# Will this change to a Trainium2 kernel pass its check?

The kernel runs 3 model parts in a row (loftr, wavlm, wan) on the 8 cores of one Trainium2 chip. It is written with Tile and Bass and kept as a source tree under src/, which a build step joins into one file. The check builds it, runs it in the instruction-level simulator with the race detector on, and compares the outputs with a reference. The source before the change passes.

## The change

~~~diff
--- a/src/common/direct.py
+++ b/src/common/direct.py
@@ -7,22 +7,23 @@
     return get_dma_mask_from_physical(physical(arm, src), physical(arm, dst))
 def arrivals(arm, rank, targets):
     return sum(bin(engines(arm, s, rank)).count("1") for s in range(8) if rank in targets(s))
-def send_all(tc, cc, parcels, targets, acquire):
-    got, sent = cc.sems
+def send_all(tc, cc, parcels, targets, outs):
+    *slots, sent = cc.sems
     for arm in tc.SwitchCoreId([mybir.EngineType.Pool], n=NODE):
         rank = arm.logical % 8
         count = 0
-        for to in targets(rank):
-            pa = PhysicalAddress.from_phys(physical(arm, to), node_id=0)
-            mask = engines(arm, rank, to)
-            for dst, src in parcels(rank):
+        for got, (dst, src) in zip(slots, parcels(rank)):
+            for to in targets(rank):
+                pa = PhysicalAddress.from_phys(physical(arm, to), node_id=0)
+                mask = engines(arm, rank, to)
                 cc.remote_dma(dst, src, remote_sem=got, local_sem=sent, pid=pa.pnc, routing_id=pa.rid, dma_engine_mask=mask)
                 count += bin(mask).count("1")
         if count:
             cc.wait_inc(sent, count, acquire_for_writing=[src for _, src in parcels(rank)], block_collective=True)
         else:
-            cc.wait_entry_barrier(synchronizes=acquire)
-        total = arrivals(arm, rank, targets) * len(parcels(rank))
-        if total:
-            cc.wait_inc(got, total, acquire=acquire)
+            cc.wait_entry_barrier(synchronizes=outs)
+        total = arrivals(arm, rank, targets)
+        for got, out in zip(slots, outs):
+            if total:
+                cc.wait_inc(got, total, acquire=[out])
 
--- a/src/common/exchange.py
+++ b/src/common/exchange.py
@@ -47,9 +47,9 @@
         with ExitStack() as stack:
             if self.last is not None:
                 stack.enter_context(tc.issue_after(self.last))
-            self._take(2, stream)
+            self._take(len(outs) + 1, stream)
             cc = stack.enter_context(tc.collective(
-                replica_groups=ALL, shared_outs=outs, sems=2, stream=stream, alternate_barrier_sems=True))
+                replica_groups=ALL, shared_outs=outs, sems=len(outs) + 1, stream=stream, alternate_barrier_sems=True))
             send_all(tc, cc, parcels, targets, outs)
     def finish(self):
         for stream in list(self.open):
--- a/src/common/ffn.py
+++ b/src/common/ffn.py
@@ -39,20 +39,17 @@
         if n % CHUNK == CHUNK - 1:
             act.holds(dst, at=act.n)
             dve.holds(dst, at=dve.n)
-def fold(h, k, *, parts, bias, banks):
-    nc, pe = h.nc, h.pe
-    counts = []
-    for b, bank in enumerate(banks):
-        nc.tensor.matmul(
-            bank[:, 0:384], lhsT=bias, rhs=k["pick64"][0 : bias.shape[0], b * 6 : b * 6 + 6, :], start=True, stop=False,
-            skip_group_check=True,
-        )
-        for c in range(2):
-            for r in range(8):
-                ins = nc.tensor.matmul(
-                    bank[:, c * 192 : c * 192 + 192], lhsT=k["ident"][:, :], rhs=parts[2 * b + c][:, r, :, :], start=False,
-                    stop=r == 7, skip_group_check=True,
-                )
-        counts.append(pe.up(ins))
-    return counts
+def fold(h, k, *, parts, bias, bank, first=0):
+    nc = h.nc
+    nc.tensor.matmul(
+        bank[:, 0:384], lhsT=bias, rhs=k["pick64"][0 : bias.shape[0], first : first + 6, :], start=True, stop=False,
+        skip_group_check=True,
+    )
+    for c, part in enumerate(parts):
+        for r in range(8):
+            ins = nc.tensor.matmul(
+                bank[:, c * 192 : c * 192 + 192], lhsT=k["ident"][:, :], rhs=part[:, r, :, :], start=False, stop=r == 7,
+                skip_group_check=True,
+            )
+    return h.pe.up(ins)
 
--- a/src/schedule.py
+++ b/src/schedule.py
@@ -124,13 +124,14 @@
         y0.store(nc.sync, outs[0][8 * NA :, :], NA, NB)
         y1.store(nc.sync, outs[1][:, :])
     wan.keep_warm(h, k, 10)
-    wan.clear_rows(h, n)
     wan.feed_forward(h, k, n)
     x.scatter(*((flat(n[f"n_parts{c}"]), flat(n[f"n_part{c}"])) for c in range(4)))
     wan.finish(h, k, n)
-    x.direct([n["n_yall"][:, :, :]], lambda rank: [(n["n_yall"][:, rank, :], n["n_ynat"][:, :])], lambda rank: [0], "root")
+    yall = [n[f"n_yall{b}"] for b in range(2)]
+    x.direct([y[:, :, :] for y in yall], lambda rank: [(y[:, rank, :], n[f"n_ynat{b}"][:, :]) for b, y in enumerate(yall)],
+             lambda rank: [0], "root")
     x.finish()
-    for half in range(2):
-        dst = outs[2][:, half * 768 : half * 768 + 768].rearrange("(r p) f -> p r f", p=NA)
-        (nc.sync, nc.scalar)[half].dma_start(out=dst, in_=n["n_yall"][half * 64 : half * 64 + 64, :, :])
+    for b, y in enumerate(yall):
+        dst = outs[2][:, b * 768 : b * 768 + 768].rearrange("(r p) f -> p r f", p=NA)
+        (nc.sync, nc.scalar)[b].dma_start(out=dst, in_=y[:, :, :])
 
--- a/src/wan/close.py
+++ b/src/wan/close.py
@@ -11,15 +11,18 @@
     )
 def finish(h, k, t):
     nc, pe, act, dve = h.nc, h.pe, h.act, h.dve
-    done = ffn.fold(h, k, parts=[t[f"n_parts{c}"] for c in range(4)], bias=t["n_bias"][:, 3, :], banks=h.bank[0:2])
-    have = gated(h, t, banks=h.bank[0:2], done=done, gate=GATE2, base=lambda b: t["n_x3"][:, 6 * b : 6 * b + 6, :], out="n_x2")
-    view = h.bank[2][:, 0:384].bitcast(BF16)
+    parts = [t[f"n_parts{c}"] for c in range(4)]
     for b in range(2):
-        act.wait(dve, have[b])
-        pe.wait(act, act.up(nc.scalar.copy(t["n_y"][:, 6 * b : 6 * b + 6, :], t["n_x2"][:, 6 * b : 6 * b + 6, :])))
+        bank, turned = h.bank[b], h.bank[2 + b]
+        done = ffn.fold(h, k, parts=parts[2 * b : 2 * b + 2], bias=t["n_bias"][:, 3, :], bank=bank, first=6 * b)
+        cols = slice(6 * b, 6 * b + 6)
+        (have,) = gated(h, t, banks=[bank], done=[done], gate=GATE2 + 6 * b, base=lambda _, c=cols: t["n_x3"][:, c, :], out="n_x2", at=6 * b)
+        act.wait(dve, have)
+        pe.wait(act, act.up(nc.scalar.copy(t["n_y"][:, cols, :], t["n_x2"][:, cols, :])))
+        view = turned[0:N, 0:384].bitcast(BF16)
         for i in range(6):
-            out = view[b * N : b * N + N, i * 128 : i * 128 + 128]
-            ins = nc.tensor.transpose(out, t["n_y"][:, 6 * b + i, :], k["ident"][:, :])
-    act.wait(pe, pe.up(ins))
-    act.up(nc.scalar.copy(t["n_ynat"][:, :], view))
+            ins = nc.tensor.transpose(view[:, i * 128 : i * 128 + 128], t["n_y"][:, 6 * b + i, :], k["ident"][:, :])
+        act.wait(pe, pe.up(ins))
+        act.up(nc.scalar.copy(t[f"n_ynat{b}"][:, :], view))
+        act.holds(t[f"n_ynat{b}"], at=act.n)
 
--- a/src/wan/layer.py
+++ b/src/wan/layer.py
@@ -86,10 +86,6 @@
     with h.section("wan_zeros"):
         h.pool.up(h.nc.gpsimd.memset(t["n_q2p"][:, :, 1:3, :], 0.0))
         h.pool.holds(t["n_q2p"])
-def clear_rows(h, t):
-    with h.section("wan_clear"):
-        h.pool.up(h.nc.gpsimd.memset(t["n_yall"][:, :, :], 0.0))
-        h.pool.holds(t["n_yall"])
 def token_stages(h, k, t, w):
     with h.section("wan_tokens"):
         x2b = tokens.output(h, k, t, w["w_y"][:, :, :])
@@ -107,6 +103,11 @@
         bias = k["vecs2"][:, B_UP : B_UP + 5]
         x = _names(t, *(f"hg{c}" for c in range(4)))
         have = ffn.up(h, x=x, w=t["n_wup"], bias=bias, hid=t["n_hid"], tiles=UP_TILES, rows=UP_ROWS, banks=h.bank)
+        h.pool.wait(h.act, have[0])
+        for b in range(2):
+            ins = h.nc.gpsimd.memset(t[f"n_yall{b}"][:, :, :], 0.0)
+        h.pool.up(ins)
+        h.pool.holds(*_names(t, "yall0", "yall1"))
         part = _names(t, *(f"part{c}" for c in range(4)))
         ffn.down(h, hid=t["n_hid"], w=t["n_wdown"], part=part, tiles=UP_TILES, rows=UP_ROWS, banks=h.bank, have=have, reuse=UP_TILES)
         h.pe.holds(*x, *_names(t, "wup", "wdown", "hid"), *h.bank)
@@ -115,7 +116,7 @@
 def finish(h, k, t):
     with h.section("wan_finish"):
         close.finish(h, k, t)
-        h.pe.holds(*_names(t, "parts0", "parts1", "parts2", "parts3", "bias", "y"), k["pick64"], k["ident"], *h.bank[0:3])
-        h.act.holds(*_names(t, "x2", "y", "ynat"), *h.bank[0:3])
-        h.dve.holds(*_names(t, "x2", "x3", "mods"), *h.bank[0:3])
+        h.pe.holds(*_names(t, "parts0", "parts1", "parts2", "parts3", "bias", "y"), k["pick64"], k["ident"], *h.bank[0:4])
+        h.act.holds(*_names(t, "x2", "y"), *h.bank[0:4])
+        h.dve.holds(*_names(t, "x2", "x3", "mods"), *h.bank[0:4])
 
--- a/src/wan/plan.py
+++ b/src/wan/plan.py
@@ -67,7 +67,9 @@
     ("n_rs", [128, 64], F32, "AC", 22528),
     ("n_hid", [112, 5, 512], BF16, "WM", 18432),
     ("n_y", [128, 12, 64], BF16, "AC", 0),
-    ("n_ynat", [128, 768], BF16, "AC", 3072),
-    ("n_yall", [128, 8, 768], BF16, "WM", 0),
+    ("n_ynat0", [64, 768], BF16, "AC", 3072),
+    ("n_ynat1", [64, 768], BF16, "AC", 4608),
+    ("n_yall0", [64, 8, 768], BF16, "WM", 0),
+    ("n_yall1", [64, 8, 768], BF16, "AC", 6144),
 ]
 
--- a/src/wan/tokens.py
+++ b/src/wan/tokens.py
@@ -8,11 +8,11 @@
     return bank[:, 0 : 6 * n].rearrange("p (k n) -> p k n", n=n)
 def quarters(t, name):
     return lambda k: t[f"n_w{name}{k // 3}"][:, k % 3, :]
-def gated(h, t, *, banks, done, gate, base, out):
+def gated(h, t, *, banks, done, gate, base, out, at=0):
     nc, dve = h.nc, h.dve
     counts = []
     for b, bank in enumerate(banks):
-        cols = slice(6 * b, 6 * b + 6)
+        cols = slice(at + 6 * b, at + 6 * b + 6)
         dve.wait(h.pe, done[b])
         dve.then(nc.vector.tensor_tensor(
             t[out][:, cols, :], tiles(bank), t["n_mods"][:, gate + 6 * b : gate + 6 * b + 6].unsqueeze(2).to_broadcast([128, 6, N]), ALU.mult))
--- a/src/wavlm/close.py
+++ b/src/wavlm/close.py
@@ -30,7 +30,7 @@
 def finish(h, k, t):
     nc, pe, act, dve = h.nc, h.pe, h.act, h.dve
     bank = h.bank[2]
-    (done,) = ffn.fold(h, k, parts=[t["w_parts0"], t["w_parts1"]], bias=t["w_bias"][:, 4, :], banks=[bank])
+    done = ffn.fold(h, k, parts=[t["w_parts0"], t["w_parts1"]], bias=t["w_bias"][:, 4, :], bank=bank)
     dve.wait(pe, done)
     x2 = dve.up(nc.vector.tensor_tensor(
         t["w_x2"][:, :, :], bank[:, 0:384].rearrange("p (k n) -> p k n", n=N), t["w_n"][:, :, :], ALU.add))
~~~

## Review

The diff moves n_yall1 to AC at offset 6144 and n_ynat1 to AC at 4608, and memsets both n_yall tiles during feed_forward. From the src/wan/plan.py hunk: which other tiles lie in AC and WM, at which offsets, and do their bytes overlap the new tiles?

~~~text
$ cat -n src/wan/plan.py | sed -n '1,75p'
1	from src.common.arena import BF16, F32
2	ROWS = [
3	    ("n_wmod", [128, 12, 1152], BF16, "W1", 36864),
4	    *((f"n_wo{q}", [128, 3, 1536], BF16, "W1", 9216 * q) for q in range(4)),
5	    *((f"n_wcq{q}", [128, 3, 1536], BF16, "W1", 36864 + 9216 * q) for q in range(4)),
6	    *((f"n_wco{q}", [128, 3, 1536], BF16, "W2", 9216 * q) for q in range(4)),
7	    ("n_wup", [128, 12, 560], BF16, "W1", 0),
8	    ("n_wdown", [112, 5, 1536], BF16, "W1", 13440),
9	    *((f"n_hg{c}", [128, 8, 3, 64], BF16, "W1", 36864 + 3072 * c) for c in range(4)),
10	    *((f"n_part{c}", [128, 8, 3, 64], BF16, "W1", 49152 + 3072 * c) for c in range(4)),
11	    *((f"n_parts{c}", [128, 8, 3, 64], BF16, "W1", 61440 + 3072 * c) for c in range(4)),
12	    ("n_raw", [128, 12, 3, 256], BF16, "W1", 0),
13	    ("n_wckv", [128, 12, 384], BF16, "WM", 18432),
14	    ("n_wf", [128, 6, 6, 128], BF16, "WF", 0),
15	    ("n_mem", [128, 2, 1536], BF16, "W2", 36864),
16	    ("n_memT", [128, 12, 256], BF16, "W2", 27648),
17	    ("n_junk", [128, 1536], BF16, "AC", 33472),
18	    ("n_junk32", [128, 2, 3, 128], F32, "W2", 30720),
19	    ("n_kvs2", [128, 2, 2, 192], BF16, "W1", 18432),
20	    ("n_kv2g", [128, 2, 2, 8, 192], BF16, "WM", 0),
21	    ("n_k2T", [128, 12, 256], BF16, "WM", 12288),
22	    ("n_modg", [128, 72], F32, "CK", 15456),
23	    ("n_mods", [128, 72], F32, "CK", 15744),
24	    ("n_sc", [128, 12], BF16, "CK", 16032),
25	    ("n_mod0", [128, 12], BF16, "CK", 16064),
26	    ("n_bslot", [128, 8], F32, "CK", 16096),
27	    ("n_btmp", [128, 6], F32, "CK", 16320),
28	    ("n_msend", [128, 9], F32, "CK", 16160),
29	    ("n_gg", [128, 12], F32, "CK", 16224),
30	    ("n_r2", [128, 2], F32, "CK", 16288),
31	    ("n_bias", [12, 4, 128], BF16, "CK", 7264),
32	    ("n_bckv", [1, 384], BF16, "CK", 5152),
33	    ("n_wn", [128, 6, 64], BF16, "AC", 29888),
34	    ("n_ng", [128, 8, 6, 64], BF16, "W2", 18432),
35	    ("n_csn", [128, 12, 64], BF16, "W1", 64512),
36	    ("n_dup", [128, 12, 128], BF16, "W2", 24576),
37	    ("n_cs", [128, 2, 768], BF16, "WM", 24576),
38	    ("n_kq", [128, 1792], BF16, "AC", 0),
39	    ("n_rot", [128, 1792], BF16, "AC", 3584),
40	    ("n_sqr", [128, 2, 512], BF16, "AC", 7168),
41	    ("n_t1", [128, 2, 512], BF16, "AC", 9216),
42	    ("n_t2", [128, 2, 512], BF16, "AC", 33472),
43	    ("n_rk", [128, 512], F32, "AC", 11264),
44	    ("n_p", [128, 3, 512], BF16, "AC", 13312),
45	    ("n_v", [128, 4, 256], BF16, "AC", 16384),
46	    ("n_pT", [128, 4, 768], BF16, "WM", 18432),
47	    ("n_srow", [1, 1024], BF16, "AC", 25280),
48	    ("n_sg", [8, 1024], BF16, "AC", 31424),
49	    ("n_neg", [128, 6], F32, "AC", 23296),
50	    ("n_tot", [128, 6], F32, "AC", 23328),
51	    ("n_rq", [128, 6], F32, "AC", 23360),
52	    ("n_send", [128, 8, 2, 64], BF16, "AC", 18432),
53	    ("n_recv", [128, 8, 2, 64], BF16, "AC", 20480),
54	    ("n_mixB", [128, 4, 64], BF16, "AC", 22784),
55	    ("n_x2", [128, 12, 64], F32, "W2", 36864),
56	    ("n_x2b", [128, 12, 64], BF16, "W2", 39936),
57	    ("n_x3", [128, 12, 64], F32, "W2", 41472),
58	    ("n_x3b", [128, 12, 64], BF16, "W2", 44544),
59	    ("n_q2p", [128, 6, 4, 64], BF16, "AC", 0),
60	    ("n_p2", [128, 6, 256], BF16, "AC", 3072),
61	    ("n_pT2", [128, 12, 128], BF16, "AC", 6144),
62	    ("n_cmix", [128, 12, 64], BF16, "AC", 9216),
63	    ("n_c", [128, 12, 64], F32, "AC", 10752),
64	    ("n_sq", [128, 12, 64], BF16, "AC", 13824),
65	    ("n_n", [128, 12, 64], BF16, "AC", 15360),
66	    *((f"n_h3{c}", [128, 3, 64], BF16, "AC", 16896 + 384 * c) for c in range(4)),
67	    ("n_rs", [128, 64], F32, "AC", 22528),
68	    ("n_hid", [112, 5, 512], BF16, "WM", 18432),
69	    ("n_y", [128, 12, 64], BF16, "AC", 0),
70	    ("n_ynat", [128, 768], BF16, "AC", 3072),
71	    ("n_yall", [128, 8, 768], BF16, "WM", 0),
72	]
~~~

The src/wan/plan.py hunk puts n_yall1 at AC 6144 with 8*768*2 = 12288 bytes, so up to 18432: by the offsets listed, on its 64 partitions it covers, among others, n_pT2, n_cmix, n_c, n_sq, n_n and n_h30 to n_h33 (16896 plus 4*384). n_yall0 shares WM 0 to 12288 with n_kv2g. Hazards: the memset against late readers of those tiles, tile release order, per-slot semaphore counts, pool blocking. From the src/wan/layer.py hunk: who holds those tiles last?

~~~text
$ cat -n src/wan/layer.py | sed -n '50,122p'
50	    with h.section("wan_tables"):
51	        rope.tables(h, k, t, h.bank[4:6])
52	        h.pe.holds(t["n_dup"], k["ident"], *h.bank[4:6])
53	        h.act.holds(t["n_cs"], h.bank[5])
54	        h.dve.holds(*_names(t, "csn", "dup", "cs"), h.bank[4])
55	def input_norm(h, k, t, w):
56	    with h.section("wan_input"):
57	        close.input_norm(h, k, t, w, lambda i: None)
58	        h.pe.holds(w["w_y"], w["w_sq"], k["ones"], *h.bank[6:8])
59	        h.act.holds(w["w_c"], w["w_sq"], w["w_rs"], h.bank[7])
60	        h.dve.holds(w["w_y"], w["w_c"], w["w_rs"], t["n_wn"], *h.bank[6:8])
61	def queries_keys(h, k, t):
62	    with h.section("wan_qk"):
63	        qkv.project(h, k, t)
64	        h.pe.holds(*_names(t, "ng", "wf", "sqr"), k["cols"], *h.bank[0:6])
65	        h.act.holds(*_names(t, "sqr", "bslot"), *h.bank[0:6])
66	        h.dve.holds(*_names(t, "kq", "bslot"), k["vecs2"], *h.bank[0:6])
67	def values_rope(h, k, t):
68	    with h.section("wan_rope"):
69	        done = []
70	        for i, slot in enumerate((KA, KB, QA, QB)):
71	            done.append(rope.rotate(
72	                h, k, t, at=qkv.AT[slot], n=qkv.WIDTH[slot], bank=h.bank[i], buffer=i % 2, free=done[i - 2] if i > 1 else 0,
73	                table=512 if slot == QB else 0))
74	        qkv.values(h, t)
75	        h.pe.holds(*_names(t, "ng", "wf", "kq"), k["swap"], *h.bank[0:4], *h.bank[6:8])
76	        h.act.holds(t["n_v"], *h.bank[6:8])
77	        h.dve.holds(*_names(t, "v", "kq", "cs", "t1", "t2", "rot"), *h.bank[0:4], *h.bank[6:8])
78	def self_attention(h, k, t):
79	    with h.section("wan_selfatt"):
80	        keys, rq = selfatt.scales(h, k, t)
81	        selfatt.attention(h, k, t, keys, rq)
82	        h.pe.holds(*_names(t, "sg", "rot", "p", "v", "pT"), k["ones"], k["ident"], *h.bank)
83	        h.act.holds(*_names(t, "rk", "rq", "p", "neg", "tot", "pT", "send", "bslot"), *h.bank)
84	        h.dve.holds(*_names(t, "rk", "rq", "rot", "p", "neg", "tot", "pT", "send", "bslot"), k["percore"], *h.bank)
85	def zeros(h, t):
86	    with h.section("wan_zeros"):
87	        h.pool.up(h.nc.gpsimd.memset(t["n_q2p"][:, :, 1:3, :], 0.0))
88	        h.pool.holds(t["n_q2p"])
89	def clear_rows(h, t):
90	    with h.section("wan_clear"):
91	        h.pool.up(h.nc.gpsimd.memset(t["n_yall"][:, :, :], 0.0))
92	        h.pool.holds(t["n_yall"])
93	def token_stages(h, k, t, w):
94	    with h.section("wan_tokens"):
95	        x2b = tokens.output(h, k, t, w["w_y"][:, :, :])
96	        q = tokens.queries(h, k, t, x2b)
97	        cmix = tokens.cross(h, k, t, q)
98	        x3b = tokens.cross_output(h, k, t, cmix)
99	        tokens.second_norm(h, k, t, x3b)
100	        h.table(GELU)
101	        h.pe.holds(*_names(t, "mixB", "bias", "x2b", "sq", "q2p", "k2T", "p2", "pT2", "kv2g", "cmix", "wco0", "wco1", "wco2", "wco3", "x3b"))
102	        h.pe.holds(k["pick64"], k["ones"], k["ident"], *h.bank)
103	        h.act.holds(*_names(t, "x2", "x2b", "sq", "rs", "p2", "neg", "tot", "pT2", "cmix", "x3", "x3b", "c", "n", "mods"), *h.bank)
104	        h.dve.holds(*_names(t, "mixB", "x2", "mods", "q2p", "rs", "neg", "tot", "p2", "pT2", "cmix", "x3", "c", "n"), w["w_y"], *h.bank)
105	def feed_forward(h, k, t):
106	    with h.section("wan_ffn"):
107	        bias = k["vecs2"][:, B_UP : B_UP + 5]
108	        x = _names(t, *(f"hg{c}" for c in range(4)))
109	        have = ffn.up(h, x=x, w=t["n_wup"], bias=bias, hid=t["n_hid"], tiles=UP_TILES, rows=UP_ROWS, banks=h.bank)
110	        part = _names(t, *(f"part{c}" for c in range(4)))
111	        ffn.down(h, hid=t["n_hid"], w=t["n_wdown"], part=part, tiles=UP_TILES, rows=UP_ROWS, banks=h.bank, have=have, reuse=UP_TILES)
112	        h.pe.holds(*x, *_names(t, "wup", "wdown", "hid"), *h.bank)
113	        h.act.holds(t["n_hid"], k["vecs2"], *h.bank)
114	        h.dve.holds(*h.bank)
115	def finish(h, k, t):
116	    with h.section("wan_finish"):
117	        close.finish(h, k, t)
118	        h.pe.holds(*_names(t, "parts0", "parts1", "parts2", "parts3", "bias", "y"), k["pick64"], k["ident"], *h.bank[0:3])
119	        h.act.holds(*_names(t, "x2", "y", "ynat"), *h.bank[0:3])
120	        h.dve.holds(*_names(t, "x2", "x3", "mods"), *h.bank[0:3])
~~~

From the src/schedule.py hunk, which drops wan.clear_rows and sends into two n_yall tiles: where is n_h3 sent, on which stream, and what precedes wan.feed_forward in the program order?

~~~text
$ cat -n src/schedule.py | sed -n '75,140p'
75	    wan.modulation(h, k, n)
76	    x.gather((n["n_modg"][:, :].rearrange("p (r c) -> p r c", r=8), n["n_msend"][:, :]), stream="mod")
77	    y0.send(x, l["l_ynat"], w["w_xg1"][:, :, :, :])
78	    with s.block(h, "stream_cq0", gate=w["w_xg1"]):
79	        wan_loads.square(s, n, ins, "cq", range(0, 2))
80	    wavlm.feed_forward(h, k, w)
81	    x.scatter(*((flat(w[f"w_parts{c}"]), flat(w[f"w_part{c}"])) for c in range(2)))
82	    wan.rope_tables(h, k, n)
83	    wan.spread(h, k, n)
84	    wan.fold(h, n, range(0, 3))
85	    wan.keep_warm(h, k, 8)
86	    with s.block(h, "stream_cq2", gate=w["w_parts1"]):
87	        wan_loads.square(s, n, ins, "cq", range(2, 3))
88	    wavlm.finish(h, k, w)
89	    wan.input_norm(h, k, n, w)
90	    x.gather((flat(n["n_ng"]), flat3(n["n_wn"])))
91	    x.after(n["n_ng"][:, :, :, :])
92	    x.gather((n["n_kv2g"][:, :, :, :, :].rearrange("p t a r c -> p (t a) r c"), flat(n["n_kvs2"], "p t a c -> p (t a) c")),
93	             pattern="R p j c -> S p j R c", stream="quiet")
94	    wan.fold(h, n, range(3, 6))
95	    wan.keep_warm(h, k, 12)
96	    with s.block(h, "stream_cq3", gate=n["n_ng"]):
97	        wan_loads.square(s, n, ins, "cq", range(3, 4))
98	        wan_loads.square(s, n, ins, "o", range(0, 1))
99	    wan.queries_keys(h, k, n)
100	    x.gather((n["n_sg"][:, :], n["n_srow"][:, :]), pattern="R p f -> S (R p) f")
101	    x.settle("quiet")
102	    wan.values_rope(h, k, n)
103	    wan.keep_warm(h, k, 6, bank=5)
104	    with s.block(h, "stream_co", gate=n["n_sg"]):
105	        wan_loads.square(s, n, ins, "o", range(1, 4))
106	        wan_loads.square(s, n, ins, "co", range(0, 1))
107	    wan.self_attention(h, k, n)
108	    x.scatter((flat(n["n_recv"]), flat(n["n_send"])))
109	    wan.normal_keys(h, k, n)
110	    wan.turn_keys(h, k, n)
111	    wan.keep_warm(h, k, 3)
112	    wan.zeros(h, n)
113	    wavlm.rows_out(h, k, w)
114	    with s.block(h, "stream_last", gate=n["n_recv"]):
115	        wan_loads.square(s, n, ins, "co", range(1, 4))
116	    wan.token_stages(h, k, n, w)
117	    with s.block(h, "stream_ffn"):
118	        wan_loads.feed_forward(s, n, ins)
119	    x.gather(*((flat(n[f"n_hg{c}"]), flat3(n[f"n_h3{c}"])) for c in range(4)))
120	    y1.send(x, w["w_ynat"], n["n_hg3"][:, :, :, :])
121	    gate = nc.sync.keepalive_nop([nc.sync.lower_ap(n["n_hg3"][:, :, :, :])])
122	    with tc.issue_after(gate.ins):
123	        y0.store(nc.sync, outs[0][0 : 8 * NA, :], 0, NA)
124	        y0.store(nc.sync, outs[0][8 * NA :, :], NA, NB)
125	        y1.store(nc.sync, outs[1][:, :])
126	    wan.keep_warm(h, k, 10)
127	    wan.clear_rows(h, n)
128	    wan.feed_forward(h, k, n)
129	    x.scatter(*((flat(n[f"n_parts{c}"]), flat(n[f"n_part{c}"])) for c in range(4)))
130	    wan.finish(h, k, n)
131	    x.direct([n["n_yall"][:, :, :]], lambda rank: [(n["n_yall"][:, rank, :], n["n_ynat"][:, :])], lambda rank: [0], "root")
132	    x.finish()
133	    for half in range(2):
134	        dst = outs[2][:, half * 768 : half * 768 + 768].rearrange("(r p) f -> p r f", p=NA)
135	        (nc.sync, nc.scalar)[half].dma_start(out=dst, in_=n["n_yall"][half * 64 : half * 64 + 64, :, :])
~~~

From the src/common/exchange.py hunk, which raises the semaphore number of direct from 2 to len(outs) + 1: what does _take allow for a stream, and how do scatter and direct order a collective after the one before?

~~~text
$ cat -n src/common/exchange.py | sed -n '1,75p'
1	from contextlib import ExitStack
2	from src.common.direct import send_all
3	ALL = [list(range(8))]
4	RING = 8
5	GATHER, SCATTER, ROWS = "R p f -> S p R f", "R p S f -> S p R f", "R (S p) f -> S (R p) f"
6	class Exchange:
7	    def __init__(self, tc):
8	        self.tc, self.last, self.open, self.taken = tc, None, {}, 0
9	    def settle(self, stream=None):
10	        if stream in self.open:
11	            cc, slot, count, sources, _ = self.open.pop(stream)
12	            cc.wait_inc(slot, count, acquire_for_writing=sources, block_collective=True)
13	    def _take(self, slots, stream):
14	        self.settle(stream)
15	        self.taken += slots
16	        for other in [o for o, sends in self.open.items() if self.taken - sends[-1] > RING]:
17	            self.settle(other)
18	    def _sends(self, pairs, stream=None, **how):
19	        tc = self.tc
20	        with ExitStack() as stack:
21	            if self.last is not None:
22	                stack.enter_context(tc.issue_after(self.last))
23	            self._take(len(pairs) + 1, stream)
24	            outs = [dst for dst, _ in pairs]
25	            cc = stack.enter_context(tc.collective(replica_groups=ALL, shared_outs=outs, sems=len(pairs) + 1, stream=stream))
26	            *slots, sent = cc.sems
27	            incs = [
28	                cc.remote_dma_broadcast_einops(dst, src, remote_sem=got, local_sem=sent, **how)
29	                for got, (dst, src) in zip(slots, pairs)
30	            ]
31	            for got, inc, (dst, _) in zip(slots, incs, pairs):
32	                cc.wait_inc(got, inc, acquire=[dst])
33	            own = tc.nc.gpsimd.remote_dma_broadcast_local_sem_inc * len(pairs)
34	            self.open[stream] = (cc, sent, own, [src for _, src in pairs], self.taken - len(pairs) - 1)
35	            self.last = cc.last_trigger.ins
36	    def gather(self, *pairs, pattern=GATHER, stream=None):
37	        self._sends(pairs, stream=stream, repeat=pattern)
38	    def scatter(self, *pairs, pattern=SCATTER):
39	        self._sends(pairs, rearrange=pattern)
40	    def after(self, arrived):
41	        pool = self.tc.nc.gpsimd
42	        with self.tc.issue_after(self.last):
43	            gate = pool.keepalive_nop([pool.lower_ap(arrived)])
44	        self.last = gate.ins
45	    def direct(self, outs, parcels, targets, stream):
46	        tc = self.tc
47	        with ExitStack() as stack:
48	            if self.last is not None:
49	                stack.enter_context(tc.issue_after(self.last))
50	            self._take(2, stream)
51	            cc = stack.enter_context(tc.collective(
52	                replica_groups=ALL, shared_outs=outs, sems=2, stream=stream, alternate_barrier_sems=True))
53	            send_all(tc, cc, parcels, targets, outs)
54	    def finish(self):
55	        for stream in list(self.open):
56	            self.settle(stream)
~~~

src/common/exchange.py lines 33-35 keep the n_h3 sources open until settle, and _take settles another stream when taken minus its first exceeds RING 8. y1.send at src/schedule.py:120 lies between that gather and the memset. Where are direct, settle and send defined and called, and with how many outs?

~~~text
$ grep -rnE '\.direct\(|settle\(|def send|y[01] = |class .*:|arena|\.last\b|def holds|Arena' src
src/wan/plan.py:1:from src.common.arena import BF16, F32
src/wavlm/plan.py:1:from src.common.arena import BF16, F32
src/wavlm/exchange.py:11:    x.direct([kg[:, :, :, :], vn[:, :, :]], parcels, targets, "window")
src/schedule.py:2:from src.common.arena import Arena, BF16
src/schedule.py:24:    arena = Arena(nc)
src/schedule.py:29:    k = arena.plan(consts.ROWS)
src/schedule.py:30:    l, w, n = arena.plan(loftr_plan.ROWS), arena.plan(wavlm_plan.ROWS), arena.plan(wan_plan.ROWS)
src/schedule.py:34:    y0, y1 = Rows(nc, "y0_all", NA + NB, BF16), Rows(nc, "y1_all", NA, BF16)
src/schedule.py:101:    x.settle("quiet")
src/schedule.py:131:    x.direct([n["n_yall"][:, :, :]], lambda rank: [(n["n_yall"][:, rank, :], n["n_ynat"][:, :])], lambda rank: [0], "root")
src/common/arena.py:11:class Arena:
src/common/arena.py:15:        self.fence = nc.alloc_sbuf_tensor("arena", [128, TOTAL], mybir.dt.uint8, align_bytes=32)
src/common/stream.py:4:class Stream:
src/common/lanes.py:3:class Lane:
src/common/lanes.py:16:    def holds(self, *tensors, at=None):
src/common/lanes.py:18:class Hands:
src/common/root.py:1:class Rows:
src/common/root.py:10:    def send(self, x, src, after):
src/common/root.py:12:        x.direct([self.all[:, :, :]], lambda rank: [(self.all[rank, :, :], src[:, :])], lambda rank: [0], "root")
src/common/consts.py:3:from src.common.arena import BF16, F32
src/common/direct.py:10:def send_all(tc, cc, parcels, targets, acquire):
src/common/exchange.py:6:class Exchange:
src/common/exchange.py:8:        self.tc, self.last, self.open, self.taken = tc, None, {}, 0
src/common/exchange.py:9:    def settle(self, stream=None):
src/common/exchange.py:14:        self.settle(stream)
src/common/exchange.py:17:            self.settle(other)
src/common/exchange.py:21:            if self.last is not None:
src/common/exchange.py:22:                stack.enter_context(tc.issue_after(self.last))
src/common/exchange.py:35:            self.last = cc.last_trigger.ins
src/common/exchange.py:42:        with self.tc.issue_after(self.last):
src/common/exchange.py:44:        self.last = gate.ins
src/common/exchange.py:48:            if self.last is not None:
src/common/exchange.py:49:                stack.enter_context(tc.issue_after(self.last))
src/common/exchange.py:56:            self.settle(stream)
src/loftr/plan.py:1:from src.common.arena import BF16, F32
src/build.py:3:The modules import each other as usual, by full path: "from src.common.arena import place", "from src.common import arena".
src/build.py:43:class Module:
~~~

src/wan/plan.py:1 imports from src.common.arena, the file that likely places the tiles by pool and offset. How does a tile there take over bytes from an earlier tile, and what releases the earlier one?

~~~text
$ cat -n src/common/arena.py | sed -n '1,80p'
1	from concourse import mybir
2	BF16, F32 = mybir.dt.bfloat16, mybir.dt.float32
3	SIZES = dict(W1=73728, W2=46080, WM=27648, WF=9216, CK=16384, AC=38912)
4	def region_starts():
5	    at, out = 0, {}
6	    for name, size in SIZES.items():
7	        out[name] = at
8	        at += size
9	    return out, at
10	STARTS, TOTAL = region_starts()
11	class Arena:
12	    def __init__(self, nc):
13	        self.nc = nc
14	        self.base = -(-nc.sbuf_base // 32) * 32
15	        self.fence = nc.alloc_sbuf_tensor("arena", [128, TOTAL], mybir.dt.uint8, align_bytes=32)
16	        self.placed = {}
17	    def place(self, name, shape, dtype, region, offset=0):
18	        size = mybir.dt.size(dtype)
19	        for n in shape[1:]:
20	            size *= n
21	        assert offset % 32 == 0 and offset + size <= SIZES[region], (name, offset, size, region)
22	        t = self.nc.alloc_sbuf_tensor_at(name, list(shape), dtype, offset=self.base + STARTS[region] + offset)
23	        self.placed[name] = t
24	        return t
25	    def plan(self, rows):
26	        return {name: self.place(name, shape, dtype, region, offset) for name, shape, dtype, region, offset in rows}
~~~

src/common/root.py:12 gives y1.send one out, so _take adds 2 after the 5 of the n_hg gather: 7 is not above RING 8, and n_h3 stays unsettled at the memset. The arena places tiles statically, with no release. From the h.pool.holds and h.pool.wait of the diff: what do holds and wait in src/common/lanes.py do?

~~~text
$ cat -n src/common/lanes.py | sed -n '1,60p'
1	from contextlib import contextmanager
2	LN_EXP, GELU = "natural_log_exp_and_others", "gelu_apprx_tanh_and_others"
3	class Lane:
4	    def __init__(self, tc, engine, name):
5	        self.e, self.sem, self.n, self.held = engine, tc.alloc_semaphore(name), 0, []
6	    def up(self, ins, by=1):
7	        ins.then_inc(self.sem, by)
8	        self.n += by
9	        return self.n
10	    def then(self, ins):
11	        self.wait(self, self.up(ins))
12	        return self.n
13	    def wait(self, lane, count):
14	        if count:
15	            self.e.wait_ge(lane.sem, count)
16	    def holds(self, *tensors, at=None):
17	        self.held.append((at, [t[:] for t in tensors]))
18	class Hands:
19	    def __init__(self, tc):
20	        self.tc, self.nc = tc, tc.nc
21	        nc = tc.nc
22	        self.pe, self.act, self.dve, self.pool = (
23	            Lane(tc, e, n) for e, n in ((nc.tensor, "pe"), (nc.scalar, "act"), (nc.vector, "dve"), (nc.gpsimd, "pool"))
24	        )
25	        self.sp = Lane(tc, nc.sync, "sp")
26	        self.lanes = [self.pe, self.act, self.dve, self.pool, self.sp]
27	        self._me = {}
28	        self.bank = [nc.alloc_psum_tensor(f"bank{i}", [128, 512]) for i in range(8)]
29	    def me(self, engine):
30	        key = str(engine.engine)
31	        if key not in self._me:
32	            self._me[key] = engine.partition_id()
33	        return self._me[key]
34	    def table(self, name):
35	        self.nc.scalar.preload_act_table_set(name)
36	    @contextmanager
37	    def section(self, name, extra=()):
38	        done = {}
39	        lanes = [*self.lanes, *extra]
40	        for lane in lanes:
41	            lane.n, lane.held = 0, []
42	        with self.tc.tile_critical(name=name, done=done):
43	            yield
44	            for lane in lanes:
45	                assert lane.n or not lane.held, f"{name}: {lane.sem} holds tensors but never counts"
46	                if lane.n:
47	                    done[(lane.sem, lane.n)] = []
48	                for at, tensors in lane.held:
49	                    done.setdefault((lane.sem, at or lane.n), []).extend(tensors)
~~~

Lines 33-35 of src/common/exchange.py leave the n_h3 sources to a later wait_inc with acquire_for_writing. Which files and lines in lib/concourse define acquire_for_writing and block_collective?

~~~text
$ grep -rnE 'acquire_for_writing|block_collective' lib/concourse
(library or docs, not printed)
~~~

src/common/lanes.py:42-49 shows each section is one tile_critical, and holds publishes the lane count that frees a tensor. The grep pointed to lib/concourse/tile.py:733-806 for wait_inc and lib/concourse/open_sends.py:656 for a message on missing waits. What does the text around line 656 do to a write that overlaps an unsettled source such as n_h3?

~~~text
$ cat -n lib/concourse/open_sends.py | sed -n '600,679p'
(library or docs, not printed)
~~~

The same grep gave lib/concourse/tile.py:733-806 as the body of wait_inc with its acquire_for_writing text. src/common/exchange.py:9-12 settles n_h3 at the n_parts scatter, after the memset in program order. How does Tile treat a writer that comes before that wait?

~~~text
$ cat -n lib/concourse/tile.py | sed -n '736,812p'
(library or docs, not printed)
~~~

The wait_inc text says of a source that this core's local_sem sends read and that is named in acquire_for_writing that this core's later writes of it wait, so the settle at the n_parts scatter does not cover the earlier memset; lib/concourse/open_sends.py is about ring resets instead. The acquire_for_writing grep also pointed to lib/concourse/tile.py:607-679. Does that text let Tile hold a source writer without such a wait?

~~~text
$ cat -n lib/concourse/tile.py | sed -n '603,682p'
(library or docs, not printed)
~~~

From the src/common/ffn.py hunk and h.pool.wait(h.act, have[0]): the memset waits on the count that ffn.up returns first. Which instruction raises that count, and does it need anything from peers beyond what arrived in n_hg on this core?

~~~text
$ cat -n src/common/ffn.py | sed -n '1,58p'
1	from concourse import mybir
2	ACT = mybir.ActivationFunctionType
3	CHUNK = 3
4	def up(h, *, x, w, bias, hid, tiles, rows, banks):
5	    nc, pe, act = h.nc, h.pe, h.act
6	    counts = []
7	    kt = CHUNK * len(x)
8	    for c, xc in enumerate(x):
9	        for i in range(tiles):
10	            for j in range(CHUNK):
11	                k = CHUNK * c + j
12	                ins = nc.tensor.matmul(
13	                    banks[i][0:rows, :], lhsT=w[:, k, i * rows : (i + 1) * rows], rhs=xc[:, :, j, :], start=k == 0, stop=k == kt - 1
14	                )
15	            if c == len(x) - 1:
16	                act.wait(pe, pe.up(ins))
17	                counts.append(act.up(nc.scalar.activation(
18	                    hid[0:rows, i, :], banks[i][0:rows, :], ACT.Gelu_apprx_tanh, bias=bias[0:rows, i : i + 1])))
19	    return counts
20	def down(h, *, hid, w, part, tiles, rows, banks, have, reuse):
21	    nc, pe, act, dve = h.nc, h.pe, h.act, h.dve
22	    order = [*banks[reuse:], *banks[:reuse]]
23	    out = []
24	    for n in range(CHUNK * len(part)):
25	        bank = order[n % len(order)]
26	        if n >= len(order):
27	            pe.wait(*out[n - len(order)])
28	        for i in range(tiles):
29	            if n == 0:
30	                pe.wait(act, have[i])
31	            ins = nc.tensor.matmul(
32	                bank[:, :], lhsT=w[0:rows, i, n * 128 : (n + 1) * 128], rhs=hid[0:rows, i, :], start=i == 0, stop=i == tiles - 1
33	            )
34	        done = pe.up(ins)
35	        lane, copy = (act, nc.scalar.copy) if n % 2 else (dve, nc.vector.tensor_copy)
36	        lane.wait(pe, done)
37	        dst = part[n // CHUNK]
38	        out.append((lane, lane.up(copy(dst[:, :, n % CHUNK, :], bank[:, :].rearrange("p (s t) -> p s t", s=8)))))
39	        if n % CHUNK == CHUNK - 1:
40	            act.holds(dst, at=act.n)
41	            dve.holds(dst, at=dve.n)
42	def fold(h, k, *, parts, bias, banks):
43	    nc, pe = h.nc, h.pe
44	    counts = []
45	    for b, bank in enumerate(banks):
46	        nc.tensor.matmul(
47	            bank[:, 0:384], lhsT=bias, rhs=k["pick64"][0 : bias.shape[0], b * 6 : b * 6 + 6, :], start=True, stop=False,
48	            skip_group_check=True,
49	        )
50	        for c in range(2):
51	            for r in range(8):
52	                ins = nc.tensor.matmul(
53	                    bank[:, c * 192 : c * 192 + 192], lhsT=k["ident"][:, :], rhs=parts[2 * b + c][:, r, :, :], start=False,
54	                    stop=r == 7, skip_group_check=True,
55	                )
56	        counts.append(pe.up(ins))
57	    return counts
~~~

src/common/ffn.py:8-19 shows that have[0] follows PE matmuls on hg0 to hg3 of this core alone. lib/concourse/tile.py:603-682 says that Tile does not follow the completion of a send with local_sem, and leaves it to the kernel to announce the count, in the arm that issued the send, with a wait_inc on that slot that names the sources in acquire_for_writing. The question now is whether the check reports the memset against the n_h3 sends. Parcel order in src/wavlm/exchange.py and the ring slots were not followed to the end and stay open.

## Verdict

1. The change puts n_yall1 at AC 6144, 8*768*2 = 12288 bytes, so up to 18432, and clears it in feed_forward. The old n_yall lay in WM at 0 to 12288. n_h30 to n_h33 lie in AC at 16896 to 16896 + 4*384 = 18432 (src/wan/plan.py:66), so they are overwritten on the 64 partitions of n_yall1.
2. These tiles are the sources of the gather at src/schedule.py:119. src/common/exchange.py:33-35 leaves its local count open. y1.send has one out (src/common/root.py:12), so 5 + 2 = 7 slots are taken, not above RING 8, and _take does not settle it. The n_parts scatter (src/schedule.py:129) settles it, after the memset in program order.
3. acquire_for_writing holds later writes, and Tile does not track the completion of such sends (with local_sem). The memset follows their issue, not their reads.
4. The new pool wait on have[0] (src/common/ffn.py:8-19) proves arrival of n_hg on this core, not that its own sends to peers have read n_h3. This weighs most: a data race.
5. Of the other AC tiles under n_yall1, token_stages holds n_pT2 and n_cmix by PE, Act and DVE, n_sq by PE and Act, n_c and n_n by Act and DVE (src/wan/layer.py:101-104); n_rot, n_sqr, n_t1, n_rk, n_p and n_v are held in earlier sections (lines 64-84); n_ynat1 ends at 4608 + 1536 = 6144, before n_yall1.
6. Open, weighed as likely harmless: one slot per out in send_all, with the window parcels unread, and the ring slots reused.

Forecast: data race.

## The check

~~~text
tile_stack_loftr_wavlm_wan.py: 40 modules, 2019 lines
E   concourse.bass_interp.WorkerRaceCondition: Worker process crashed during simulation: 1 (exit code 1), 2 (exit code 1), 3 (exit code 1), 4 (exit code 1), 5 (exit code 1), 6 (exit code 1), 7 (exit code 1), 8 (exit code 1)
E   Worker 1 raised bass_rust.RaceCondition: Single-core race (core 0)
E   WRITE(timed_kernel/n_yall1_275) without proper synchronization with prior op READ(timed_kernel/n_h30_265) that updates collective_5_88 to 112, but this WRITE only waited on collective_5_88 >= 96. The prior op reads the source of core 0's remote-DMA group 32: 8 of 8 directions arrived; core 0 semaphore 123: arrival value 66, this WRITE is ordered after 80; core 7 semaphore 123: arrival value 66, this WRITE is ordered after 64; core 4 semaphore 123: arrival value 66, this WRITE is ordered after 64; core 3 semaphore 123: arrival value 66, this WRITE is ordered after 64; core 5 semaphore 123: arrival value 66, this WRITE is ordered after 64; core 2 semaphore 123: arrival value 66, this WRITE is ordered after 64; core 6 semaphore 123: arrival value 66, this WRITE is ordered after 64; core 1 semaphore 123: arrival value 66, this WRITE is ordered after 64 (semaphore values counted in increments since the start of the program).
E   Prior Instruction I-4709 :  PL RemoteDMABroadcastHostgenTriggerAnt wait:S[monotonic_255]>=R[Pool_monotonic_255_cnt] out=[dt.bfloat16@timed_kernel/n_hg0_199_set:[[1536, 128], [1, 1536]]] in=[dt.bfloat16@timed_kernel/n_h30_265_set:[[192, 128], [1, 192]]] contiguous_bytes=384 remote_sem=123 remote_sem_name=collective_1_88 local_sem_update=SyncUpdate(sync_type='semaphore', id=127, ant_name='collective_5_88', update_mode='sem-add-imm', update_value=16, update_reg=None) src_stride_d=0 src_stride_i=262144 src_stride_j=0 dst_stride_s=384 dst_stride_i=262144 dst_stride_j=0 dim_i=128 dim_j=1 dst_shared=False cce=0 cce_dtype=0 replica_group_size=8 port_peer_only=False  layer=timed_kernel
E   Current Instruction I-5084 :  PL Memset out=[dt.bfloat16@timed_kernel/n_yall1_275_set:[[6144, 64], [1, 6144]]] mode=Const constant=0  update:S[pool]++1 layer=timed_kernel
E   Prior READ AP: PhysicalAccessPattern(ap=[[192, 128], [1, 192]], offset=0, dtype=dt.bfloat16, dynamic_ap_info=None, memref='timed_kernel/n_h30_265', memsetref='timed_kernel/n_h30_265_set', shape_register=None, bass_ap=None)
E   Current WRITE AP: PhysicalAccessPattern(ap=[[6144, 64], [1, 6144]], offset=0, dtype=dt.bfloat16, dynamic_ap_info=None, memref='timed_kernel/n_yall1_275', memsetref='timed_kernel/n_yall1_275_set', shape_register=None, bass_ap=None)
E   Shadow view of prior READ:2110
E   Shadow view of current WRITE:2278
E   Prior Instruction Traceback:
E     File "test_sim_stack_loftr_wavlm_wan.py", line 1161, in test_tile_stack_loftr_wavlm_wan
E       _rtest()
E     File "test_sim_stack_loftr_wavlm_wan.py", line 867, in test_tile_stack_loftr_wavlm_wan
E       _ret = tile_stack_loftr_wavlm_wan_kernel(tc, ins, outs)
E     File "src/main.py:19, in tile_stack_loftr_wavlm_wan_kernel
E       schedule__run(tc, ins, outs)
E     File "src/schedule.py:119, in schedule__run
E       x.gather(*((schedule__flat(n[f"n_hg{c}"]), schedule__flat3(n[f"n_h3{c}"])) for c in range(4)))
E     File "src/common/exchange.py:37, in gather
E       self._sends(pairs, stream=stream, repeat=pattern)
E     File "src/common/exchange.py:28, in _sends
E       cc.remote_dma_broadcast_einops(dst, src, remote_sem=got, local_sem=sent, **how)
E     File "concourse/tile.py", line 989, in remote_dma_broadcast_einops
E     File "concourse/bass.py", line 830, in remote_dma_broadcast_einops
E   Current Instruction Traceback:
E     File "test_sim_stack_loftr_wavlm_wan.py", line 1161, in test_tile_stack_loftr_wavlm_wan
E       _rtest()
E     File "test_sim_stack_loftr_wavlm_wan.py", line 867, in test_tile_stack_loftr_wavlm_wan
E       _ret = tile_stack_loftr_wavlm_wan_kernel(tc, ins, outs)
E     File "src/main.py:19, in tile_stack_loftr_wavlm_wan_kernel
E       schedule__run(tc, ins, outs)
E     File "src/schedule.py:127, in schedule__run
E       wan_layer__feed_forward(h, k, n)
E     File "src/wan/layer.py:108, in wan_layer__feed_forward
E       ins = h.nc.gpsimd.memset(t[f"n_yall{b}"][:, :, :], 0.0)
E   caused by RuntimeError: in instruction I-5084: OpDebugInfo(OpDebugInfoData { op_name: None, tensorizer_id: None, filename: Some("tile_stack_loftr_wavlm_wan.py"), lineno: Some(1486), bass_funcname: Some("wan_layer__feed_forward"), kernel_name: Some("test_tile_stack_loftr_wavlm_wan:timed_kernel"), 
E   (The other workers' errors are in this exception's `raised`, and on stderr.)
1 failed
~~~

## Finding the cause

The check reports a single-core race: the n_yall1 memset on Pool was ordered after collective_5_88 at 96, while the n_h30 send raises it to 112. A settle ahead of the memset is the natural cure. From the open point on wavlm/exchange.py and the holds on n_h3: which lines send the window parcels and write or hold the h3 tiles?

~~~text
$ grep -rnE 'n_h3|parcels|"h3|n_yall|n_ynat|clear_rows' src
src/wan/tokens.py:115:        chunks=[t[f"n_h3{c}"] for c in range(4)])
src/wan/layer.py:108:            ins = h.nc.gpsimd.memset(t[f"n_yall{b}"][:, :, :], 0.0)
src/wan/close.py:26:        act.up(nc.scalar.copy(t[f"n_ynat{b}"][:, :], view))
src/wan/close.py:27:        act.holds(t[f"n_ynat{b}"], at=act.n)
src/wan/plan.py:66:    *((f"n_h3{c}", [128, 3, 64], BF16, "AC", 16896 + 384 * c) for c in range(4)),
src/wan/plan.py:70:    ("n_ynat0", [64, 768], BF16, "AC", 3072),
src/wan/plan.py:71:    ("n_ynat1", [64, 768], BF16, "AC", 4608),
src/wan/plan.py:72:    ("n_yall0", [64, 8, 768], BF16, "WM", 0),
src/wan/plan.py:73:    ("n_yall1", [64, 8, 768], BF16, "AC", 6144),
src/wavlm/exchange.py:3:    def parcels(rank):
src/wavlm/exchange.py:11:    x.direct([kg[:, :, :, :], vn[:, :, :]], parcels, targets, "window")
src/schedule.py:119:    x.gather(*((flat(n[f"n_hg{c}"]), flat3(n[f"n_h3{c}"])) for c in range(4)))
src/schedule.py:130:    yall = [n[f"n_yall{b}"] for b in range(2)]
src/schedule.py:131:    x.direct([y[:, :, :] for y in yall], lambda rank: [(y[:, rank, :], n[f"n_ynat{b}"][:, :]) for b, y in enumerate(yall)],
src/common/direct.py:10:def send_all(tc, cc, parcels, targets, outs):
src/common/direct.py:15:        for got, (dst, src) in zip(slots, parcels(rank)):
src/common/direct.py:22:            cc.wait_inc(sent, count, acquire_for_writing=[src for _, src in parcels(rank)], block_collective=True)
src/common/exchange.py:45:    def direct(self, outs, parcels, targets, stream):
src/common/exchange.py:53:            send_all(tc, cc, parcels, targets, outs)
~~~

The printed traceback shows one worker; the message says that the other workers' errors are in the same exception. Does check.log name any race besides n_yall1 against n_h30?

~~~text
$ grep -rnE 'without proper synchronization|SemaphoreRace|potentially conflicting|uninitialized' check.log
527:E   WRITE(timed_kernel/n_yall1_275) without proper synchronization with prior op READ(timed_kernel/n_h30_265) that updates collective_5_88 to 112, but this WRITE only waited on collective_5_88 >= 96. The prior op reads the source of core 0's remote-DMA group 32: 8 of 8 directions arrived; core 0 semaphore 123: arri
~~~

The one match in check.log is the pair n_yall1 against n_h30 on core 0; it names no other race. The src grep shows n_h3 filled at src/wan/tokens.py:115 and sent at src/schedule.py:119; the window parcels start at src/wavlm/exchange.py:3 and their order stays unread. The question now is whether settling the gather ahead of feed_forward orders the memset.

The message names the n_yall1 memset at src/wan/layer.py:108 as a write that waited for collective_5_88 at 96, while the n_h30 send, issued at src/common/exchange.py:28 for src/schedule.py:119, raises it by 16 to 112 when its source is read. src/wan/plan.py:73 put n_yall1 over AC 6144 to 18432, which takes in n_h30 to n_h33 (line 66). _sends leaves the local count open, y1.send brings the slots taken to 5 + 2 = 7, not above RING 8, so the wait is traced at the n_parts scatter, behind the memset. The wait on have[0] covers arrivals on this core, not the reads by its own sends. Placing n_yall1 over these tiles set this off; the old memset too was traced between the gather and the n_parts scatter, but in WM.

~~~diff
--- a/src/schedule.py
+++ b/src/schedule.py
@@ -124,6 +124,7 @@
         y0.store(nc.sync, outs[0][8 * NA :, :], NA, NB)
         y1.store(nc.sync, outs[1][:, :])
     wan.keep_warm(h, k, 10)
+    x.settle()
     wan.feed_forward(h, k, n)
     x.scatter(*((flat(n[f"n_parts{c}"]), flat(n[f"n_part{c}"])) for c in range(4)))
     wan.finish(h, k, n)
~~~

The wait on the local count of the n_hg gather is traced ahead of the memset and names the n_h3 tiles in acquire_for_writing, so the reported race should go. The check likely passes; a later hazard, hidden so far by this stop, remains possible.

~~~text
tile_stack_loftr_wavlm_wan.py: 40 modules, 2020 lines
Relative error of output 0 in the simulator: 3.018e-03
Relative error of output 1 in the simulator: 8.437e-03
Relative error of output 2 in the simulator: 8.072e-03
1 passed
~~~

## Why

The change places n_yall1 in AC at 6144 to 18432 (src/wan/plan.py), over n_h30 to n_h33 at 16896 to 18432. Those tiles are the sources of the n_hg gather at src/schedule.py:119, whose local wait was traced at the n_parts scatter, behind the memset in wan.feed_forward. The run raised RaceCondition: the n_yall1 memset had waited for collective_5_88 at 96, while the n_h30 read raises it to 112. With x.settle() ahead of wan.feed_forward the check passed; the runs do not isolate whether its block_collective=True or its acquire_for_writing list gave the order.

In these runs, the memset over n_h3 failed with the gather's local wait traced behind it and held with that wait ahead; the earlier source passed with its n_yall memset ahead of that wait, but in WM.

Read before the verdict: src/wan/plan.py:1-75, src/wan/layer.py:50-122, src/schedule.py:75-140, src/common/exchange.py:1-75, src/common/arena.py:1-80, src/common/lanes.py:1-60, lib/concourse/open_sends.py:600-679, lib/concourse/tile.py:736-812, lib/concourse/tile.py:603-682, src/common/ffn.py:1-58.
